# Will this change to a Trainium2 kernel pass its check?

The kernel runs 3 model parts in a row (pythia410, gru, glmedge) on the 8 cores of one Trainium2 chip. It is written with Tile and Bass and kept as a source tree under src/, which a build step joins into one file. The check builds it, runs it in the instruction-level simulator with the race detector on, and compares the outputs with a reference. The source before the change passes.

## The change

~~~diff
--- a/src/common/consts.py
+++ b/src/common/consts.py
@@ -1,6 +1,6 @@
 from src.common.names import ALU, BF16, F32, FAR, P
 def table():
-    return [("ident", (P, P), BF16), ("ones", (P, P), BF16), ("avg", (P, P), BF16), ("mask", (P, 2, P), BF16), ("power", (P, 1), F32)]
+    return [("ident", (P, P), BF16), ("ones", (P, P), BF16), ("avg", (P, P), BF16), ("mask", (P, 2, P), BF16), ("power", (P, 1), F32), ("ident32", (P, P), F32)]
 def make(L, k):
     pool = L.pool
     g = pool.eng
--- a/src/common/norms.py
+++ b/src/common/norms.py
@@ -1,6 +1,20 @@
-from src.common.names import ALU
-def rsqrt(dve, pool, out, v, eps, power):
-    read = dve.mark(dve.eng.tensor_scalar(out, v, eps, None, op0=ALU.add))
-    pool.wait(read)
-    return read, pool.mark(pool.eng.tensor_tensor(out, out, power.to_broadcast(list(out.shape)), op=ALU.pow))
+from src.common.names import ALU, P
+from src.common.pe import chain
+def power(L, k, col, v, eps):
+    dve, pool, n = L.dve, L.pool, v.shape[0]
+    a = dve.mark(dve.eng.tensor_scalar(col, v, eps, None, op0=ALU.add))
+    pool.wait(k.ready, a)
+    return pool.mark(pool.eng.tensor_tensor(col, col, k.power[0:n, :], op=ALU.pow))
+def inverse_root(L, k, ring, tiles, n, eps, col):
+    pe, blocks = L.pe, [(at, min(P, n - at)) for at in range(0, n, P)]
+    bank, done = ring.take(pe), []
+    for j, (at, rows) in enumerate(blocks):
+        v = bank.f32(2)[0:rows, j:j + 1]
+        L.dve.wait(pe.mark(chain(pe, v, [(t[:, at:at + rows], k.avg[:, 0:1]) for t in tiles])))
+        done.append(power(L, k, col[0:rows, j:j + 1], v, eps))
+    yield 0.3
+    pe.wait(*done, k.wide_in)
+    for j, (at, rows) in enumerate(blocks):
+        ins = pe.eng.matmul(bank.f32(n)[:, at:at + rows], col[0:rows, j:j + 1].to_broadcast([rows, P]), k.ident32[0:rows, 0:rows], start=True, stop=True)
+    return bank, pe.mark(ins)
 
--- a/src/glmedge/attend.py
+++ b/src/glmedge/attend.py
@@ -21,9 +21,9 @@
     yield 0.7
     m.s = bank = ring.take(pe)
     s = bank.t[0:BG, 0:257]
-    pe.wait(a, pr)
+    pe.wait(a, pr, k.wide_in)
     for j in range(2):
-        pe.eng.transpose(s[:, j * P:(j + 1) * P], m.sT[:, j, :], m.ident32[:])
+        pe.eng.transpose(s[:, j * P:(j + 1) * P], m.sT[:, j, :], k.ident32[:])
     m.s_in = pe.mark(pe.eng.matmul(s[:, 256:257], m.pr[:].rearrange("p b g -> p (b g)"), m.one[:], start=True, stop=True))
     yield 0.7
 def soft(L, m, k, ring):
--- a/src/glmedge/plan.py
+++ b/src/glmedge/plan.py
@@ -4,9 +4,9 @@
 BG = B * G
 def early():
     return [("wkv", (P, KT, 256), BF16), ("kT", (P, B, 2, P), BF16), ("vc", (P, B, 2, P), BF16), ("kc", (P, 2, 4, 2, P), BF16, (0, 3)), ("csb", (P, 2), BF16),
-            ("csf", (P, 2), F32), ("swap", (P, 64, 2), BF16), ("rt", (P, P), BF16), ("sel", (BG, B), BF16), ("one", (P, 1), F32), ("ident32", (P, P), F32),
+            ("csf", (P, 2), F32), ("swap", (P, 64, 2), BF16), ("rt", (P, P), BF16), ("sel", (BG, B), BF16), ("one", (P, 1), F32),
             ("yg", (P, CORES, 48), BF16), ("y", (P, CORES, B), BF16), ("sqy", (P, CORES, B), BF16), ("h", (P, KT, B), BF16),
-            ("rs", (P, B), F32), ("qkv", (P, 6, B), BF16), ("qT", (P, B, G), BF16), ("kn", (P, B), BF16), ("vn", (B, P), BF16),
+            ("rs", (P, 2), F32), ("root", (P, B), F32), ("qkv", (P, 6, B), BF16), ("qT", (P, B, G), BF16), ("kn", (P, B), BF16), ("vn", (B, P), BF16),
             ("pr", (P, B, G), F32), ("mx", (BG, 2), F32), ("den", (BG, 2), F32),
             ("pn", (BG, B), BF16), ("pT", (P, 2, BG), BF16), ("pnT", (B, BG), BF16),
             ("mixb", (P, G, B), BF16), ("y2T", (P, 2, 48), BF16)]
--- a/src/glmedge/prepare.py
+++ b/src/glmedge/prepare.py
@@ -17,7 +17,6 @@
     dve = L.dve
     e = dve.eng
     dve.wait(*m.cs_in, m.swap_in, k.ready)
-    e.tensor_copy(m.ident32[:], k.ident[:])
     a = dve.mark(e.tensor_copy(m.csf[:], m.csb[:]))
     dve.wait(a)
     a = dve.mark(e.tensor_scalar(m.rt[:], m.swap[:].rearrange("p i r -> p (i r)"), m.csf[:, 1:2], None, op0=ALU.mult))
--- a/src/glmedge/project.py
+++ b/src/glmedge/project.py
@@ -1,5 +1,5 @@
 from src.common.names import ALU, BF16, CORES, P, bass
-from src.common.norms import rsqrt
+from src.common.norms import inverse_root
 from src.common.pe import chain
 from src.glmedge.config import B, EPS, G, KT
 def rms(L, m, v, k, ring, pid, yg_in):
@@ -12,13 +12,12 @@
     for i in range(2):
         ins = dve.eng.tensor_tensor(m.h[:, 8 * i:8 * i + 8, :], m.y[:], v.f32("e_g_a", 8 * i, 8).unsqueeze(2).to_broadcast([P, 8, B]), op=ALU.mult)
     m.h_in = dve.mark(ins)
-    bank = ring.take(pe)
     pe.wait(a)
-    a = pe.mark(chain(pe, bank.f32(B), [(k.avg[:], m.sqy[:, i, :]) for i in range(CORES)]))
-    dve.wait(a)
-    read, m.rs_in = rsqrt(dve, L.pool, m.rs[:], bank.f32(B), EPS, k.power[:])
-    bank.free = (read,)
-    yield 0.3
+    root, r = yield from inverse_root(L, k, ring, [m.sqy[:, i, :] for i in range(CORES)], B, EPS, m.rs)
+    act.wait(r)
+    m.root_in = act.mark(act.eng.copy(m.root[:], root.f32(B)))
+    root.free = (m.root_in,)
+    yield 0.1
 def project(L, m, ring):
     pe, dve = L.pe, L.dve
     bank = ring.take(pe)
@@ -28,8 +27,8 @@
         pe.wait(m.h_in, *(m.wkv_in if c > 3 else m.wq_in))
         a = pe.mark(chain(pe, out[:, c, :], [(w[:, i, :], m.h[:, i, :]) for i in range(KT)]))
         yield 0.45
-    dve.wait(a, m.rs_in)
-    m.qkv_in = dve.mark(dve.eng.tensor_tensor(m.qkv[:], out, m.rs[:].unsqueeze(1).to_broadcast([P, 6, B]), op=ALU.mult))
+    dve.wait(a, m.root_in)
+    m.qkv_in = dve.mark(dve.eng.tensor_tensor(m.qkv[:], out, m.root[:].unsqueeze(1).to_broadcast([P, 6, B]), op=ALU.mult))
     bank.free = (m.qkv_in,)
     yield 0.0
 def rotate(L, m, k, ring):
--- a/src/gru/mlp.py
+++ b/src/gru/mlp.py
@@ -1,5 +1,5 @@
 from src.common.names import ACT, ALU, P
-from src.common.norms import rsqrt
+from src.common.norms import inverse_root
 from src.common.pe import chain, turn
 from src.gru.config import B, EPS, KT
 def project(L, m, v, ring, X, odd, s0, s1):
@@ -7,7 +7,7 @@
     bank = ring.take(pe)
     pe.wait(m.h_in[s1], *m.wo_in)
     done = pe.mark(chain(pe, bank.f32(s1 - s0, B), [(m.wo[:, i, :], m.hT[:, s0 + 1:s1 + 1, i, :]) for i in range(KT)]))
-    x, x1 = odd.rearrange("p c t -> p (c t)")[:, cols], m.rs[:, 0, 0:n]
+    x, x1 = odd.rearrange("p c t -> p (c t)")[:, cols], m.x1[:, 0:n]
     dve.wait(done, v.ready)
     a = dve.mark(dve.eng.scalar_tensor_tensor(m.x1h[:, cols], bank.f32(n), v.f32("g_b_o"), x, op0=ALU.add, op1=ALU.add))
     b = dve.mark(dve.eng.scalar_tensor_tensor(x1, bank.f32(n), v.f32("g_b_o"), x, op0=ALU.add, op1=ALU.add))
@@ -39,21 +39,20 @@
         ins = chain(pe, out[:, u, :], [(m.wup[:, i, u * P:(u + 1) * P], m.cc[:, i, 0:n]) for i in range(KT)])
     done = pe.mark(ins)
     yield 16 * (0.004 + n * 0.00047)
-    other = ring.take(pe)
     pe.wait(m.sq_in)
-    a = pe.mark(chain(pe, other.f32(n), [(k.avg[:], m.sq[:, i, 0:n]) for i in range(KT)]))
-    dve.wait(a)
-    read, r = rsqrt(dve, L.pool, m.rs[:, 1, 0:n], other.f32(n), EPS, k.power[:])
-    other.free = (read,)
+    root, r = yield from inverse_root(L, k, ring, [m.sq[:, i, :] for i in range(KT)], n, EPS, m.rs)
+    act.wait(r, m.x1_in[s0])
+    r = act.mark(act.eng.copy(m.x1[:, 0:n], root.f32(n)))
+    root.free = (r,)
     dve.wait(r, done)
-    a = dve.mark(dve.eng.tensor_tensor(out, out, m.rs[:, 1, 0:n].unsqueeze(1).to_broadcast([P, 2, n]), op=ALU.mult))
+    a = dve.mark(dve.eng.tensor_tensor(out, out, m.x1[:, 0:n].unsqueeze(1).to_broadcast([P, 2, n]), op=ALU.mult))
     act.wait(a, m.hid_sent)
     for u in range(2):
         ins = act.eng.activation(m.hid[:, u * n:u * n + n], out[:, u, :], ACT.Relu, bias=m.bup[:, u:u + 1])
     a = act.mark(ins)
     bank.free = (a,)
     m.hg_in, m.hid_sent = X.hid.gather(m.hg[:, :, 0:2 * n], m.hid[:, 0:2 * n], "R p x -> S p R x", a)
-    yield 8 * (0.004 + n * 0.00047)
+    yield n * 0.0022
 def narrow(L, m, k, ring, X, Q, y1d, s0, s1):
     pe, act, n = L.pe, L.act, (s1 - s0) * B
     blocks = [(at, min(P, n - at)) for at in range(0, n, P)]
--- a/src/gru/plan.py
+++ b/src/gru/plan.py
@@ -7,7 +7,7 @@
             ("wdn", (P, 2 * KT, P), BF16), ("bcol", (P, 3, B), BF16), ("h0", (B, 9, P), BF16), ("hT", (P, STEPS + 1, KT, B), BF16),
             ("th", (P, 2 * B), F32), ("mine", (P, 2, B), BF16), *gates, ("bup", (P, 2), F32),
             ("x1h", (P, STEPS * B), BF16), ("x1l", (P, STEPS * B), BF16), ("xa", (P, KT, MOST), BF16), ("cc", (P, KT, MOST), BF16),
-            ("sq", (P, KT, MOST), BF16), ("rs", (P, 2, MOST), F32), ("hid", (P, 2 * MOST), BF16), ("hg", (P, CORES, 2 * MOST), BF16),
+            ("sq", (P, KT, MOST), BF16), ("x1", (P, MOST), F32), ("rs", (P, 2), F32), ("hid", (P, 2 * MOST), BF16), ("hg", (P, CORES, 2 * MOST), BF16),
             ("brow", (1, P), BF16), ("yT", (P, 48), BF16), ("rows", (P, 2, P), BF16)]
 def place(arena, at):
     t, end = arena.table("g", table(), at)
--- a/src/pythia410/ln.py
+++ b/src/pythia410/ln.py
@@ -1,4 +1,5 @@
 from src.common.names import ALU, BF16, P
+from src.common.norms import power
 from src.common.pe import turn
 from src.pythia410.config import EPS, KT, D
 def norm(L, m, k, ring, X, j):
@@ -11,12 +12,7 @@
     dve.wait(a)
     a = dve.mark(e.bn_aggr(m.mv[0:n, j, :], m.st[0:n, j].rearrange("p a s -> p (a s)")))
     dve.wait(a)
-    a = dve.mark(e.tensor_scalar(m.rs[0:n, j:j + 1], m.mv[0:n, j, 1:2], EPS, None, op0=ALU.add))
-    dve.wait(a)
-    a = dve.mark(e.reciprocal(m.rs[0:n, j:j + 1], m.rs[0:n, j:j + 1]))
-    act.wait(a)
-    a = act.mark(act.eng.sqrt(m.rs[0:n, j:j + 1], m.rs[0:n, j:j + 1]))
-    dve.wait(a)
+    dve.wait(power(L, k, m.rs[0:n, j:j + 1], m.mv[0:n, j, 1:2], EPS))
     a = dve.mark(e.tensor_scalar(m.xh[0:n, j, :], x, m.mv[0:n, j, 0:1], m.rs[0:n, j:j + 1], op0=ALU.subtract, op1=ALU.mult))
     yield 0.0
     bank = ring.take(pe)
@@ -30,9 +26,7 @@
         m.xs_in[c] = act.mark(act.eng.copy(m.xs[:, c], tx[:, :, 32 * i:32 * i + 32]))
     bank.free = (m.xs_in[c],)
     yield 0.3
-def warm(L, m, k, ring):
-    L.act.wait(k.ready)
-    L.act.eng.sqrt(m.mx[:, 0, 0, 0:1], k.ones[:, 0:1])
+def warm(L, k, ring):
     bank = ring.take(L.pe)
     L.pe.wait(k.ready)
     for _ in range(12):
--- a/src/pythia410/plan.py
+++ b/src/pythia410/plan.py
@@ -2,13 +2,13 @@
 from src.common.names import BF16, CORES, F32, P
 from src.pythia410.config import CH, CHUNKS, D, KT, NT, T
 def front():
-    return [("land", (P, 3, CORES, KT, 32), BF16, (0, 3)), ("xT1", (P, KT, CH), BF16, (0, 3)), ("xT0", (P, KT, CH), BF16), ("wqkv", (P, 3, KT, P), BF16), ("wup", (P, KT, 512), BF16), ("xb", (P, 2, 2, CH), BF16), ("sq", (P, 2, 2, CH), BF16), ("tn", (P, 2, 2, CH), BF16)]
+    return [("land", (P, 3, CORES, KT, 32), BF16, (0, 3)), ("xT1", (P, KT, CH), BF16, (0, 3)), ("xT0", (P, KT, CH), BF16), ("wqkv", (P, 3, KT, P), BF16), ("wup", (P, KT, 512), BF16)]
 def back():
     return [("bqkv", (P, 6, 64), F32), ("brow", (1, 3, P), BF16), ("bup", (P, 4), F32), ("bout", (P, 1), F32),
             ("vecb", (P, 38), BF16), ("vec", (P, 38), F32), ("cs", (P, 2, 8, NT), BF16), ("st", (P, 2, 2, 6), F32), ("mv", (P, 2, 2), F32), ("rs", (P, 2), F32), 
             ("fr", (P, 2, 4, 16), F32), ("m4", (P, 2, 4, 4, 8), F32), ("qb", (P, 2, 4, 64), BF16),
             ("wdn", (P, 4, D), BF16), ("wo", (P, D), BF16), ("qk", (66, 4, T), BF16), ("va", (P, NT, 2, 65), BF16),
-            ("mx", (P, 2, 2, 4), F32), ("nm", (P, 2, 2), BF16), ("xs", (P, CHUNKS, KT, 32), BF16, (0, 4)), ("pT", (P, 4, NT, P), BF16, (1, 5)), ("rc", (P, 2, 2), F32),
+            ("mx", (P, 2, 2, 4), F32), ("idle", (P, 1), F32), ("nm", (P, 2, 2), BF16), ("xs", (P, CHUNKS, KT, 32), BF16, (0, 4)), ("pT", (P, 4, NT, P), BF16, (1, 5)), ("rc", (P, 2, 2), F32),
             ("mix", (P, 2, 2, 64), BF16), ("mixT", (P, 2, CH), BF16), ("hid", (P, 2, 4, CH), BF16),
             ("part", (P, CORES, CH), BF16, (1, 5)), ("recv", (P, CORES, CH), BF16),
             ("xc", (P, NT, P), BF16), ("y0T", (P, CH), BF16), ("odd", (P, 4, P), BF16), ("rowsT", (P, 2, P), BF16),
@@ -23,7 +23,7 @@
     m.xT = [m.xT0, m.xT1]
     m.xh_done, m.x_in, m.xs_in, m.land_in, m.xT_in, m.xT_done, m.vec_in = {}, {}, {}, {}, {}, {}, {}
     m.qb_free, m.qk_in, m.v_in, m.nm_in, m.nm_free, m.pT_in, m.pT_free = [None] * 2, {}, {}, {}, [None] * 2, {}, [None] * 4
-    m.mix_free, m.mixT_in, m.mixT_free, m.xb_free, m.hid_in, m.hid_free = [None] * 2, {}, [None] * 2, [None] * 2, {}, [None] * 2
+    m.mix_free, m.mixT_in, m.mixT_free, m.hid_in, m.hid_free = [None] * 2, {}, [None] * 2, {}, [None] * 2
     m.part_in, m.part_sent, m.mix_in, m.recv_in, m.y_read, m.rows_sent, m.xg_in = {}, None, {}, {}, None, (), {}
     return m, mid, end
 
--- a/src/pythia410/prepare.py
+++ b/src/pythia410/prepare.py
@@ -5,6 +5,7 @@
 def constants(L, m, k):
     m.ones_in = L.pool.mark(L.pool.eng.memset(m.va[:, :, :, 64:65], 1.0))
     L.act.wait(k.ready)
+    k.wide_in = L.act.mark(L.act.eng.copy(k.ident32[:], k.ident[:]))
     for h in range(2):
         ins = L.act.eng.copy(m.qk[64:66, 2 + h, :], k.ident[64:66, 64 + h:65 + h].to_broadcast([2, T]))
     m.pick_in = L.act.mark(ins)
@@ -46,7 +47,5 @@
     b = dve.mark(dve.eng.tensor_tensor(m.bup[:], out, m.vec[:, 32:36], op=ALU.add))
     dve.eng.tensor_tensor(m.bout[:], m.vec[:, 36:37], m.vec[:, 37:38], op=ALU.add)
     bank.free = (b,)
-    dve.wait(b)
-    dve.eng.tensor_scalar(m.bup[:], m.bup[:], 0.5, None, op0=ALU.mult)
     m.wup_ready = fold(dve, [m.wup[:, j, :] for j in range(KT)], m.vec[:, 16:16 + KT], a, ready)
 
--- a/src/pythia410/up.py
+++ b/src/pythia410/up.py
@@ -1,35 +1,18 @@
-from math import pi, sqrt
-from src.common.names import ACT, ALU
+from src.common.names import ACT
 from src.common.pe import chain
 from src.pythia410.config import CH, KT
-A = sqrt(2 / pi)
-def up(L, m, ring, c):
-    pe, act, dve = L.pe, L.act, L.dve
+def up(L, m, k, ring, c):
+    pe, act = L.pe, L.act
     for hh in range(2):
         bank = ring.take(pe)
-        s = bank.f32(2, CH)
         pe.wait(m.xT_in[c], m.wup_ready)
         for a in range(2):
-            h = 2 * hh + a
-            ins = chain(pe, s[:, a, :], [(m.wup[:, i, h:512:4], m.xT[c % 2][:, i, :]) for i in range(KT)])
-            if a == 0:
-                yield 1.0
-        done = pe.mark(ins)
-        m.xT_done[c] = done
-        y, q, t = m.xb[:, hh], m.sq[:, hh], m.tn[:, hh]
-        act.wait(done, m.xb_free[hh])
-        for f, o in ((ACT.Identity, y), (ACT.Square, q)):
-            for a in range(2):
-                ins = act.eng.activation(o[:, a, :], s[:, a, :], f, bias=m.bup[:, 2 * hh + a:2 * hh + a + 1], scale=0.5)
-        e = act.mark(ins)
-        bank.free = (e,)
-        dve.wait(e)
-        x = dve.mark(dve.eng.tensor_scalar(q, q, 8 * 0.044715 * A, 2 * A, op0=ALU.mult, op1=ALU.add))
-        dve.wait(x)
-        x = dve.mark(dve.eng.tensor_tensor(q, q, y, op=ALU.mult))
-        act.wait(x)
-        x = act.mark(act.eng.activation(t, q, ACT.Tanh))
-        dve.wait(x, m.hid_free[c % 2])
-        m.xb_free[hh] = m.hid_in[c] = dve.mark(dve.eng.scalar_tensor_tensor(m.hid[:, c % 2, 2 * hh:2 * hh + 2, :], t, 1.0, y, op0=ALU.add, op1=ALU.mult))
-        yield 1.0
+            h, s = 2 * hh + a, bank.f32(2, CH)[:, a, :]
+            m.xT_done[c] = pe.mark(chain(pe, s, [(m.wup[:, i, h:512:4], m.xT[c % 2][:, i, :]) for i in range(KT)]))
+            act.wait(m.xT_done[c], m.hid_free[c % 2])
+            m.hid_in[c] = act.mark(act.eng.activation(m.hid[:, c % 2, h, :], s, ACT.Gelu_apprx_tanh, bias=m.bup[:, h:h + 1]))
+            bank.free = (m.hid_in[c],)
+            if h == 3:
+                act.eng.activation(m.idle[:], k.ones[:, 0:1], ACT.Exp)
+            yield 1.0
 
--- a/src/schedule.py
+++ b/src/schedule.py
@@ -22,10 +22,10 @@
     loads.vectors(p, S, w.pi, 0)
     loads.biases(p, S, w.pi)
     loads.qkv_weights(p, Q, w.pi)
+    loads.angles(p, S, w.pi)
+    loads.vectors(p, S, w.pi, 1)
     loads.up_weights(p, S, w.pi)
-    loads.vectors(p, S, w.pi, 1)
-    loads.angles(p, S, w.pi)
-    warm(L, p, k, ring)
+    warm(L, k, ring)
     run(norm(L, p, k, ring, w.X, 0))
     send(p, w.X, 0)
 def prepares(w):
@@ -51,14 +51,16 @@
     yield from e_prepare.rotation(L, e, k)
 def fronts(w):
     L, p, k, ring = w.L, w.p, w.k, w.ring
-    yield from spread(L, p, 0)
     for c in range(5):
         yield from qkv(L, p, k, ring, c)
-        yield from up(L, p, ring, c)
-        if c < 4:
-            yield from spread(L, p, c + 1)
         for t in (2 * c, 2 * c + 1):
             yield from attend.peaks(L, p, k, ring, t)
+def spreads(w):
+    for c in range(5):
+        yield from spread(w.L, w.p, c)
+def ups(w):
+    for c in range(5):
+        yield from up(w.L, w.p, w.k, w.ring, c)
 def backs(w):
     L, p, k, ring = w.L, w.p, w.k, w.ring
     for c in range(5):
@@ -115,24 +117,27 @@
     e_loads.values(e, S, w.ei)
     yield 0.0
     for q in range(6):
+        if q == 4:
+            e_loads.q_weights(e, S, w.ei, p.xT_in[4], p.xT_done[3])
+            yield 0.0
         e_loads.keys(e, S, w.ei, q)
         if q:
             yield 0.0
-    e_loads.q_weights(e, S, w.ei, p.xT_in[4], p.xT_done[3])
-    yield 0.0
     e_loads.out_weights(e, S, w.ei, p.xT_done[4])
     yield 0.0
 ORDER = (
-    ("PNPPOFPTTFFLNLFF FFFF F FFFF",
-     "FLO BB F BBBB FF BBBB FFBFF F BBBBBBBBB",
-     "FFFF O F BB F L BBBB FF CT BBBB L FFBCFF BBBBBBBBB",
-     "GGGGG F FFFFFFFF FC BB FT GGR KL M BBBBBBBB FF KL BBBB R O FFBCRFFR GGGGG BBBBBBBBB R",
-     "F FFFFFFFF R GGR BB C BBBB KL BBBB KL BBBB GGGR GG BCR BBBBBBBBB R L"),
-    ("FF GG C FF C FFRRFFL GGGGG FFFFFF R FFFFFF R BB EKR GG EEK BBBBBB EEEEE BBBBBB R",),
-    ("R BBBB E B EE BBBB R E BBBBB R E R EE C EEE C R",),
+    ("PNPPOXPTTFFLNLXUUFFUU FFFF",
+     "FLO BB F BBBB UU FF BBBBB UUX BBBBBBBBB",
+     "FFFF O F BB F L BBBB UU FF CT BBBBB UUC L BBBBBBBBB",
+     "GGGGG X FFFFFFFF FC BB FT GGR KL M BBBBBBBB FF KL UU BBBB R O BCUU RR GGGGGR BBBBBBBBB R",
+     "X FFFFFFFF L R GGR BB C BBBB KL BBBB KL BBBB GGGR GG BCR BBBBBBBBB R",
+     "FF R GG C FF UUUU"),
+    ("CL RR GGGGG FFFFFF R FFFFFF R BB EKR EGG RK EEEE BBBBBB EEE BBBBBB RR",
+     "BBBB E B EE BBBB"),
+    ("R E BBBBB RR E R EE C EEE C R",),
 )
 def parts(w):
-    chains = dict(P=prepares(w), N=norm(w.L, w.p, w.k, w.ring, w.X, 1), F=fronts(w), B=backs(w), C=close(w), T=late_sends(w), O=others(w), G=gru_steps(w), R=gru_rows(w),
+    chains = dict(P=prepares(w), N=norm(w.L, w.p, w.k, w.ring, w.X, 1), F=fronts(w), U=ups(w), X=spreads(w), B=backs(w), C=close(w), T=late_sends(w), O=others(w), G=gru_steps(w), R=gru_rows(w),
                   M=g_prepare.mlp(w.L, w.g, w.v, w.ring), K=glm_keys(w), E=glm(w), L=later_loads(w))
     rows = [*w.y0d[0:3], w.y1d[0]], [w.y0d[3], *w.y1d[1:3]], [w.y0d[4], w.y1d[3], w.y2d]
     begin(w)
~~~

## Review

Nothing has been read beyond the diff, which moves ident32 to the shared constants, rewrites the norms and reorders the schedule. This look asks which files make up src/.

~~~text
$ wc -l src/*
    1 src/NAME
  206 src/build.py
   23 src/common/arena.py
   32 src/common/banks.py
   15 src/common/consts.py
   24 src/common/exchange.py
    6 src/common/fold.py
   21 src/common/lanes.py
    8 src/common/names.py
    5 src/common/norms.py
    7 src/common/pe.py
   29 src/common/point.py
   12 src/common/sections.py
   20 src/common/stream.py
   26 src/common/vectors.py
    8 src/common/weave.py
   72 src/glmedge/attend.py
    7 src/glmedge/config.py
   20 src/glmedge/loads.py
   28 src/glmedge/output.py
   23 src/glmedge/plan.py
   39 src/glmedge/prepare.py
   50 src/glmedge/project.py
    8 src/gru/config.py
   16 src/gru/loads.py
   88 src/gru/mlp.py
   17 src/gru/plan.py
   33 src/gru/prepare.py
   40 src/gru/steps.py
   81 src/main.py
   87 src/pythia410/attend.py
   12 src/pythia410/config.py
   22 src/pythia410/down.py
   48 src/pythia410/ln.py
   21 src/pythia410/loads.py
   28 src/pythia410/plan.py
   51 src/pythia410/prepare.py
   32 src/pythia410/qkv.py
   12 src/pythia410/rope.py
   34 src/pythia410/total.py
   34 src/pythia410/up.py
  141 src/schedule.py
 1487 total
~~~

The listing gave the source files. This look asks how src/common/banks.py hands out and recycles banks.

~~~text
$ cat -n src/common/banks.py | sed -n '1,32p'
1	from src.common.names import F32, P
2	class Bank:
3	    def __init__(self, tensor):
4	        self.t, self.free = tensor, ()
5	    def f32(self, *shape):
6	        return self._view(self.t[:, :], shape)
7	    def bf16(self, dtype, *shape):
8	        return self._view(self.t[:, :].bitcast(dtype), shape)
9	    @staticmethod
10	    def _view(ap, shape):
11	        n = 1
12	        for k in shape:
13	            n *= k
14	        ap = ap[:, 0:n]
15	        if len(shape) == 1:
16	            return ap
17	        names = " ".join(f"d{i}" for i in range(len(shape)))
18	        return ap.rearrange(f"p ({names}) -> p {names}", **{f"d{i}": k for i, k in enumerate(shape)})
19	class Ring:
20	    def __init__(self, banks):
21	        self.banks, self.k = banks, 0
22	    def take(self, pe):
23	        for _ in self.banks:
24	            bank = self.banks[self.k % len(self.banks)]
25	            self.k += 1
26	            if bank.free is not None:
27	                pe.wait(*bank.free)
28	                bank.free = None
29	                return bank
30	        raise RuntimeError("every bank is held")
31	def all_banks(nc, stack):
32	    return [Bank(stack.enter_context(nc.psum_tensor(f"bank{k}", [P, 512], F32))) for k in range(8)]
~~~

Ring.take skips a bank whose free is None. This look asks how src/common/weave.py treats each letter, blanks and the end of a chain.

~~~text
$ cat -n src/common/weave.py | sed -n '1,8p'
1	def run(*stages):
2	    for s in stages:
3	        for _ in s:
4	            pass
5	def play(chains, *lines):
6	    for letter in "".join(lines).replace(" ", ""):
7	        if next(chains[letter], None) is None:
8	            raise ValueError(f"no piece of {letter} is left")
~~~

play takes one step of a chain per ORDER letter. Hazards under question: x1 rewritten by ACT in gru, bank reuse in the norm. This look asks which marks guard x1, rs and sq in src/gru/mlp.py.

~~~text
$ cat -n src/gru/mlp.py | sed -n '1,70p'
1	from src.common.names import ACT, ALU, P
2	from src.common.norms import rsqrt
3	from src.common.pe import chain, turn
4	from src.gru.config import B, EPS, KT
5	def project(L, m, v, ring, X, odd, s0, s1):
6	    pe, dve, n, cols = L.pe, L.dve, (s1 - s0) * B, slice(s0 * B, s1 * B)
7	    bank = ring.take(pe)
8	    pe.wait(m.h_in[s1], *m.wo_in)
9	    done = pe.mark(chain(pe, bank.f32(s1 - s0, B), [(m.wo[:, i, :], m.hT[:, s0 + 1:s1 + 1, i, :]) for i in range(KT)]))
10	    x, x1 = odd.rearrange("p c t -> p (c t)")[:, cols], m.rs[:, 0, 0:n]
11	    dve.wait(done, v.ready)
12	    a = dve.mark(dve.eng.scalar_tensor_tensor(m.x1h[:, cols], bank.f32(n), v.f32("g_b_o"), x, op0=ALU.add, op1=ALU.add))
13	    b = dve.mark(dve.eng.scalar_tensor_tensor(x1, bank.f32(n), v.f32("g_b_o"), x, op0=ALU.add, op1=ALU.add))
14	    bank.free = (b,)
15	    dve.wait(b)
16	    m.x1_in[s0] = dve.mark(dve.eng.tensor_tensor(m.x1l[:, cols], x1, m.x1h[:, cols], op=ALU.subtract))
17	    m.xa_in, _ = X.x1.gather(m.xa[:, :, 0:n], m.x1h[:, cols], "R p t -> S p R t", a)
18	    yield 8 * (0.004 + n * 0.00047)
19	def center(L, m, k, ring, s0, s1):
20	    pe, act, dve, n = L.pe, L.act, L.dve, (s1 - s0) * B
21	    bank = ring.take(pe)
22	    pe.wait(m.xa_in, k.ready)
23	    a = pe.mark(chain(pe, bank.f32(n), [(k.avg[:], m.xa[:, i, 0:n]) for i in range(KT)]))
24	    dve.wait(a)
25	    m.c_in = []
26	    for half in (slice(0, KT // 2), slice(KT // 2, KT)):
27	        c = m.cc[:, half, 0:n]
28	        m.c_in.append(dve.mark(dve.eng.tensor_tensor(c, m.xa[:, half, 0:n], bank.f32(n).unsqueeze(1).to_broadcast([P, KT // 2, n]), op=ALU.subtract)))
29	        act.wait(m.c_in[-1])
30	        m.sq_in = act.mark(act.eng.square(m.sq[:, half, 0:n], c))
31	    bank.free = (m.c_in[-1],)
32	    yield 8 * (0.004 + n * 0.00047)
33	def widen(L, m, k, ring, X, s0, s1):
34	    pe, act, dve, n = L.pe, L.act, L.dve, (s1 - s0) * B
35	    bank = ring.take(pe)
36	    pe.wait(*m.c_in, m.wup_ready)
37	    out = bank.f32(2, n)
38	    for u in range(2):
39	        ins = chain(pe, out[:, u, :], [(m.wup[:, i, u * P:(u + 1) * P], m.cc[:, i, 0:n]) for i in range(KT)])
40	    done = pe.mark(ins)
41	    yield 16 * (0.004 + n * 0.00047)
42	    other = ring.take(pe)
43	    pe.wait(m.sq_in)
44	    a = pe.mark(chain(pe, other.f32(n), [(k.avg[:], m.sq[:, i, 0:n]) for i in range(KT)]))
45	    dve.wait(a)
46	    read, r = rsqrt(dve, L.pool, m.rs[:, 1, 0:n], other.f32(n), EPS, k.power[:])
47	    other.free = (read,)
48	    dve.wait(r, done)
49	    a = dve.mark(dve.eng.tensor_tensor(out, out, m.rs[:, 1, 0:n].unsqueeze(1).to_broadcast([P, 2, n]), op=ALU.mult))
50	    act.wait(a, m.hid_sent)
51	    for u in range(2):
52	        ins = act.eng.activation(m.hid[:, u * n:u * n + n], out[:, u, :], ACT.Relu, bias=m.bup[:, u:u + 1])
53	    a = act.mark(ins)
54	    bank.free = (a,)
55	    m.hg_in, m.hid_sent = X.hid.gather(m.hg[:, :, 0:2 * n], m.hid[:, 0:2 * n], "R p x -> S p R x", a)
56	    yield 8 * (0.004 + n * 0.00047)
57	def narrow(L, m, k, ring, X, Q, y1d, s0, s1):
58	    pe, act, n = L.pe, L.act, (s1 - s0) * B
59	    blocks = [(at, min(P, n - at)) for at in range(0, n, P)]
60	    bank = ring.take(pe)
61	    out = [bank.f32(2, P)[0:rows, j, :] for j, (_, rows) in enumerate(blocks)]
62	    pe.wait(m.x1_in[s0], m.brow_in, k.ready, *m.wdn_in)
63	    for j, (at, rows) in enumerate(blocks):
64	        t = slice(s0 * B + at, s0 * B + at + rows)
65	        chain(pe, out[j], [(k.ones[0:1, 0:rows], m.brow[:]), (m.x1h[:, t], k.ident[:]), (m.x1l[:, t], k.ident[:])], first=(j == 0), last=False)
66	    pe.wait(m.hg_in)
67	    for j, (at, rows) in reversed(list(enumerate(blocks))):
68	        a = pe.mark(chain(pe, out[j], [(m.hg[:, i // 2, i % 2 * n + at:i % 2 * n + at + rows], m.wdn[:, i, :]) for i in range(2 * KT)], first=False, last=(j == 0)))
69	    act.wait(a, *m.rows_sent)
70	    for j, (_, rows) in enumerate(blocks):
~~~

Every U pair is adjacent. Open: ACT reading half a bank in up while PE starts the other half. What do the docs say on PSUM zero regions?

~~~text
$ grep -rnE 'zero.?region|pending.?zero|accumulation group|2 ?KB|same bank|same PSUM|bank (collision|conflict)' docs
(library or docs, not printed)
~~~

Open is the concurrent read and start in one PSUM bank. This look asks which lines name the changed tiles, x1_in, B, CH and GROUPS.

~~~text
$ grep -rnE 'ident32|rsqrt|m\.rs\b|m\.tn|m\.xb\b|m\.root|m\.x1\b|x1_in|pe, act|act, dve|MOST|GROUPS|^B,|^KT|EPS|^B =|BG|^D|CH\b.*=' src
src/main.py:30:    w.y1d = [block(nc, w, 1, outs[1][64 * a:64 * b, :]) for a, b in g_config.GROUPS]
src/gru/config.py:2:STEPS, B, KT = 8, 64, 8
src/gru/config.py:3:GROUPS = ((0, 1), (1, 3), (3, 5), (5, 8))
src/gru/config.py:4:MOST = 192
src/gru/config.py:5:EPS = 1e-5
src/gru/mlp.py:2:from src.common.norms import rsqrt
src/gru/mlp.py:4:from src.gru.config import B, EPS, KT
src/gru/mlp.py:10:    x, x1 = odd.rearrange("p c t -> p (c t)")[:, cols], m.rs[:, 0, 0:n]
src/gru/mlp.py:16:    m.x1_in[s0] = dve.mark(dve.eng.tensor_tensor(m.x1l[:, cols], x1, m.x1h[:, cols], op=ALU.subtract))
src/gru/mlp.py:20:    pe, act, dve, n = L.pe, L.act, L.dve, (s1 - s0) * B
src/gru/mlp.py:34:    pe, act, dve, n = L.pe, L.act, L.dve, (s1 - s0) * B
src/gru/mlp.py:46:    read, r = rsqrt(dve, L.pool, m.rs[:, 1, 0:n], other.f32(n), EPS, k.power[:])
src/gru/mlp.py:49:    a = dve.mark(dve.eng.tensor_tensor(out, out, m.rs[:, 1, 0:n].unsqueeze(1).to_broadcast([P, 2, n]), op=ALU.mult))
src/gru/mlp.py:58:    pe, act, n = L.pe, L.act, (s1 - s0) * B
src/gru/mlp.py:62:    pe.wait(m.x1_in[s0], m.brow_in, k.ready, *m.wdn_in)
src/gru/plan.py:3:from src.gru.config import B, KT, MOST, STEPS
src/gru/plan.py:7:            ("wdn", (P, 2 * KT, P), BF16), ("bcol", (P, 3, B), BF16), ("h0", (B, 9, P), BF16), ("hT", (P, STEPS + 1, KT, B), BF16),
src/gru/plan.py:9:            ("x1h", (P, STEPS * B), BF16), ("x1l", (P, STEPS * B), BF16), ("xa", (P, KT, MOST), BF16), ("cc", (P, KT, MOST), BF16),
src/gru/plan.py:10:            ("sq", (P, KT, MOST), BF16), ("rs", (P, 2, MOST), F32), ("hid", (P, 2 * MOST), BF16), ("hg", (P, CORES, 2 * MOST), BF16),
src/gru/plan.py:16:    m.hid_sent, m.rows_sent, m.x1_in = None, (), {}
src/gru/steps.py:14:    pe, act, dve = L.pe, L.act, L.dve
src/schedule.py:11:from src.gru.config import GROUPS
src/schedule.py:84:    for n, (s0, s1) in enumerate(GROUPS):
src/common/norms.py:2:def rsqrt(dve, pool, out, v, eps, power):
src/pythia410/down.py:5:    pe, act, r = L.pe, L.act, c % 2
src/pythia410/config.py:4:CH = 256
src/pythia410/config.py:6:EPS, SCALE = 1e-5, 0.125
src/pythia410/total.py:5:    pe, act, dve = L.pe, L.act, L.dve
src/pythia410/total.py:16:        o = dve.mark(dve.eng.tensor_scalar(m.odd[:, c, :], s[:, 1:CH:2], m.bout[:], None, op0=ALU.add))
src/pythia410/ln.py:3:from src.pythia410.config import EPS, KT, D
src/pythia410/ln.py:5:    pe, act, dve = L.pe, L.act, L.dve
src/pythia410/ln.py:14:    a = dve.mark(e.tensor_scalar(m.rs[0:n, j:j + 1], m.mv[0:n, j, 1:2], EPS, None, op0=ALU.add))
src/pythia410/ln.py:16:    a = dve.mark(e.reciprocal(m.rs[0:n, j:j + 1], m.rs[0:n, j:j + 1]))
src/pythia410/ln.py:18:    a = act.mark(act.eng.sqrt(m.rs[0:n, j:j + 1], m.rs[0:n, j:j + 1]))
src/pythia410/ln.py:20:    a = dve.mark(e.tensor_scalar(m.xh[0:n, j, :], x, m.mv[0:n, j, 0:1], m.rs[0:n, j:j + 1], op0=ALU.subtract, op1=ALU.mult))
src/pythia410/up.py:7:    pe, act, dve = L.pe, L.act, L.dve
src/pythia410/up.py:19:        y, q, t = m.xb[:, hh], m.sq[:, hh], m.tn[:, hh]
src/pythia410/attend.py:30:    pe, act, j, ts = L.pe, L.act, t % 2, slice(t * P, (t + 1) * P)
src/pythia410/attend.py:40:    pe, act, ts = L.pe, L.act, slice(t * P, (t + 1) * P)
src/pythia410/qkv.py:6:    pe, act, dve = L.pe, L.act, L.dve
(65 lines in all)
~~~

The grep showed GROUPS of sizes 1, 2, 2 and 3 steps with B 64, so n is 64, 128, 128 and 192. docs/trainium-docs/memories/02-psum.md lines 169 and 183 were pointed to as the group check and the bank collision. This look asks what the simulator of the check does when one engine reads a bank while PE writes its other half.

~~~text
$ cat -n docs/trainium-docs/memories/02-psum.md | sed -n '152,220p'
(library or docs, not printed)
~~~

Line 206 of 02-psum.md states the detector enforces order per bank and quadrant, whatever the bytes. This look asks where the library names that conflict and whether anything switches it off or narrows it to bytes.

~~~text
$ grep -rnE 'PsumBankConflict|BankConflict|bank_conflict|psum_bank|bank x quadrant|bank × quadrant' lib/concourse
(library or docs, not printed)
~~~

In up, two pieces share one bank; this look asks how src/common/pe.py, read whole, builds chain and turn and whether either adds a wait.

~~~text
$ grep -rnE '^.*$' src/common/pe.py
1:def chain(pe, out, pairs, first=True, last=True):
2:    for i, (w, x) in enumerate(pairs):
3:        ins = pe.eng.matmul(out, w, x, start=(first and i == 0), stop=(last and i == len(pairs) - 1))
4:    return ins
5:def turn(pe, out, in_, ident):
6:    n = in_.shape[0]
7:    return pe.eng.transpose(out, in_, ident[0:n, 0:n])
~~~

pe.py adds no wait. The grep in the library pointed to race_detector.pyi line 44; this look asks what that class reports and when it is raised.

~~~text
$ cat -n lib/concourse/race_detector.pyi | sed -n '1,80p'
(library or docs, not printed)
~~~

No wait was seen between the two up pieces. This look asks whether the PE lane gains any wait from hid_in or from ACT elsewhere, by listing the pe.wait lines of src/pythia410.

~~~text
$ grep -rnE 'pe\.wait\(' src/pythia410
src/pythia410/down.py:9:        pe.wait(m.mixT_in[c], m.hid_in[c], *m.wdn_in)
src/pythia410/total.py:8:    pe.wait(m.xc_in, m.recv_in[c])
src/pythia410/total.py:24:    pe.wait(y)
src/pythia410/ln.py:23:    pe.wait(a, k.ready)
src/pythia410/ln.py:37:    L.pe.wait(k.ready)
src/pythia410/up.py:11:        pe.wait(m.xT_in[c], m.wup_ready)
src/pythia410/prepare.py:14:    pe.wait(k.ready, *m.csr_in)
src/pythia410/prepare.py:28:    pe.wait(k.ready, *m.vec_in[0], *m.wqkv_in, *m.brow_in)
src/pythia410/prepare.py:40:    pe.wait(*m.vec_in[1], *m.wup_in)
src/pythia410/attend.py:13:            pe.wait(m.qk_in[t])
src/pythia410/attend.py:32:    pe.wait(m.nm_in[t])
src/pythia410/attend.py:47:            pe.wait(m.nm_in[t], m.pick_in)
src/pythia410/attend.py:63:        pe.wait(m.pT_in[slot], m.v_in[t], m.ones_in)
src/pythia410/attend.py:81:        pe.wait(m.mix_in[2 * c + j])
src/pythia410/qkv.py:11:        pe.wait(m.xT_in[c], m.wqkv_ready)
src/pythia410/qkv.py:24:        pe.wait(*ready[j])
~~~

The last look showed that no pe.wait in src/pythia410 stands between two halves of up, and the class at race_detector.pyi line 44 covers, among other things, two engines that use one PSUM bank inside the same 32-partition quadrant without an order between them, whatever their bytes. What does the check report on the changed kernel?

## Verdict

1. The change merges the GELU into ACT. In the new up, PE fills half a=0 of a bank, ACT reads it, and PE fills half a=1 of that same bank (2 x 256 x 4 = 2048 bytes, one bank).
2. Before, up.py lines 17 to 24 marked done after both halves, and ACT read after it.
3. Now act.wait orders the ACT read of half 0 behind PE chain 0. The pair of U letters is adjacent in each place of ORDER, so PE chain 1 follows with no pe.wait, and pe.py lines 1 to 4 add none. The ACT read of half 0 and the PE write of half 1 are unordered. race_detector.pyi lines 44 to 49 and 02-psum.md line 206 report this per bank and quadrant, bytes irrelevant.
4. inverse_root has the same fault for n = 192 (GROUPS (5, 8), B = 64): PE writes column 1 while DVE reads column 0.
5. Closed: Ring.take cannot reuse the bank inside a pair. x1: ACT waits x1_in, set by the x1l subtraction. ident32: PE waits wide_in.
6. The bank conflict weighs most, and is a data race.

Forecast: data race.

## The check

~~~text
tile_stack_pythia410_gru_glmedge.py: 40 modules, 1314 lines
E   concourse.bass_interp.WorkerRaceCondition: Worker process crashed during simulation: 1 (exit code 1), 2 (exit code 1), 3 (exit code 1), 4 (exit code 1), 5 (exit code 1), 6 (exit code 1), 7 (exit code 1), 8 (exit code 1)
E   Worker 1 raised bass_rust.PsumBankConflict: PSUM bank conflict (core 0): Activation READ(bank2) and the earlier PE WRITE(bank2) both use PSUM bank 2, partitions 0-31, and nothing orders them: the earlier instruction is PE instruction #117 and engine Activation is only synchronized with PE instructions through #109. Two engines may not access one 2048-byte PSUM bank within the same 32-partition quadrant at the same time, reads included and whether or not their bytes overlap (here partitions 0-127 on PE and 0-127 on Activation): the bank is one single-ported RAM per partition and the hardware does not arbitrate. On trn2 the NEFF runs to completion and NRT reports TRAINIUM_NC_ERROR_TYPE_PSUM_COLLISION (NRT_EXEC_COMPLETED_WITH_ERR, code 1004), a colliding read can return corrupted data and a colliding Activation or DVE write is mostly dropped; measured for every pairing of a PE write, an Activation read or write and a DVE read or write in one block, clean across quadrants and across banks. Order the two with a semaphore wait, or put them on different banks. (neuron-cc's scheduler fen
E   Prior Instruction I-562 :  PE Matmult out=[dt.float32@bank2_set+256:[[512, 128], [1, 256]]] in=[dt.bfloat16@timed_kernel/p_xT0_112_set+1792:[[2048, 128], [1, 256]], dt.bfloat16@timed_kernel/p_wup_114_set+3585:[[4096, 128], [4, 128]]] start_tensor_calc=False stop_tensor_calc=True tile_size=(128, 128) tile_position=(0, 0)  update:S[lane_pe]++1 layer=timed_kernel
E   Current Instruction I-554 : ACT Activation wait:S[lane_pe]>=9 out=[dt.bfloat16@timed_kernel/p_hid_140_set:[[2048, 128], [1, 256]]] in=[dt.float32@bank2_set:[[512, 128], [1, 256]], dt.float32@timed_kernel/p_bup_117_set:[[4, 128], [1, 1]], 1, 0] func=ActivationFunctionType.Gelu_apprx_tanh  update:S[lane_act]++1 layer=timed_kernel
E   Prior WRITE AP: PhysicalAccessPattern(ap=[[512, 128], [1, 256]], offset=256, dtype=dt.float32, dynamic_ap_info=None, memref='bank2', memsetref='bank2_set', shape_register=None, bass_ap=None)
E   Current READ AP: PhysicalAccessPattern(ap=[[512, 128], [1, 256]], offset=0, dtype=dt.float32, dynamic_ap_info=None, memref='bank2', memsetref='bank2_set', shape_register=None, bass_ap=None)
E   Prior Instruction Traceback:
E     File "test_sim_stack_pythia410_gru_glmedge.py", line 1161, in test_tile_stack_pythia410_gru_glmedge
E       _rtest()
E     File "test_sim_stack_pythia410_gru_glmedge.py", line 867, in test_tile_stack_pythia410_gru_glmedge
E       _ret = tile_stack_pythia410_gru_glmedge_kernel(tc, ins, outs)
E     File "src/main.py:44, in tile_stack_pythia410_gru_glmedge_kernel
E       store(tc, w, schedule__parts(w), tensors)
E     File "src/main.py:63, in store
E       rows = next(parts)
E     File "src/schedule.py:145, in schedule__parts
E       common_weave__play(chains, *lines)
E     File "src/common/weave.py:7, in common_weave__play
E       if next(chains[letter], None) is None:
E     File "src/schedule.py:63, in schedule__ups
E       yield from pythia410_up__up(w.L, w.p, w.k, w.ring, c)
E     File "src/pythia410/up.py:11, in pythia410_up__up
E       m.xT_done[c] = pe.mark(common_pe__chain(pe, s, [(m.wup[:, i, h:512:4], m.xT[c % 2][:, i, :]) for i in range(pythia410_config__KT)]))
E     File "src/common/pe.py:3, in common_pe__chain
E       ins = pe.eng.matmul(out, w, x, start=(first and i == 0), stop=(last and i == len(pairs) - 1))
E   Current Instruction Traceback:
E     File "test_sim_stack_pythia410_gru_glmedge.py", line 1161, in test_tile_stack_pythia410_gru_glmedge
E       _rtest()
E     File "test_sim_stack_pythia410_gru_glmedge.py", line 867, in test_tile_stack_pythia410_gru_glmedge
E       _ret = tile_stack_pythia410_gru_glmedge_kernel(tc, ins, outs)
E     File "src/main.py:44, in tile_stack_pythia410_gru_glmedge_kernel
E       store(tc, w, schedule__parts(w), tensors)
E     File "src/main.py:63, in store
E       rows = next(parts)
E     File "src/schedule.py:145, in schedule__parts
E       common_weave__play(chains, *lines)
E     File "src/common/weave.py:7, in common_weave__play
E       if next(chains[letter], None) is None:
E     File "src/schedule.py:63, in schedule__ups
E       yield from pythia410_up__up(w.L, w.p, w.k, w.ring, c)
E     File "src/pythia410/up.py:13, in pythia410_up__up
E       m.hid_in[c] = act.mark(act.eng.activation(m.hid[:, c % 2, h, :], s, common_names__ACT.Gelu_apprx_tanh, bias=m.bup[:, h:h + 1]))
E   (The other workers' errors are in this exception's `raised`, and on stderr.)
1 failed
~~~

## Finding the cause

The output confirmed a PsumBankConflict on bank 2: ACT I-554 reads half 0 while PE I-562 writes half 1, both from up.py. Will the check pass when each half takes a bank of its own and inverse_root reads after its last chain?

The message names ACT I-554, which reads bank2 at offset 0 (up.py line 13), and PE I-562, which writes bank2 at offset 256 (up.py line 11). ACT waits for lane_pe at 9, the mark of half a=0, and the next PE chain, half a=1 of the same bank, carries no wait on ACT. Before the change, both halves were marked by done before ACT read. The changed lines of up.py that set it off are the mark, the act.wait and the ACT read placed after each half; the bank taken once per hh was shared by both halves before the change too. The same pattern stands in inverse_root of norms.py: for n = 192 in gru, two blocks, DVE reads column 0 of the bank while PE starts column 1, with nothing that orders them.

~~~diff
--- a/src/common/norms.py
+++ b/src/common/norms.py
@@ -10,8 +10,10 @@
     bank, done = ring.take(pe), []
     for j, (at, rows) in enumerate(blocks):
         v = bank.f32(2)[0:rows, j:j + 1]
-        L.dve.wait(pe.mark(chain(pe, v, [(t[:, at:at + rows], k.avg[:, 0:1]) for t in tiles])))
-        done.append(power(L, k, col[0:rows, j:j + 1], v, eps))
+        a = pe.mark(chain(pe, v, [(t[:, at:at + rows], k.avg[:, 0:1]) for t in tiles]))
+    L.dve.wait(a)
+    for j, (at, rows) in enumerate(blocks):
+        done.append(power(L, k, col[0:rows, j:j + 1], bank.f32(2)[0:rows, j:j + 1], eps))
     yield 0.3
     pe.wait(*done, k.wide_in)
     for j, (at, rows) in enumerate(blocks):
--- a/src/pythia410/up.py
+++ b/src/pythia410/up.py
@@ -4,10 +4,10 @@
 def up(L, m, k, ring, c):
     pe, act = L.pe, L.act
     for hh in range(2):
-        bank = ring.take(pe)
         pe.wait(m.xT_in[c], m.wup_ready)
         for a in range(2):
-            h, s = 2 * hh + a, bank.f32(2, CH)[:, a, :]
+            bank = ring.take(pe)
+            h, s = 2 * hh + a, bank.f32(CH)
             m.xT_done[c] = pe.mark(chain(pe, s, [(m.wup[:, i, h:512:4], m.xT[c % 2][:, i, :]) for i in range(KT)]))
             act.wait(m.xT_done[c], m.hid_free[c % 2])
             m.hid_in[c] = act.mark(act.eng.activation(m.hid[:, c % 2, h, :], s, ACT.Gelu_apprx_tanh, bias=m.bup[:, h:h + 1]))
~~~

The check likely passes. Each ACT read in up then has a bank that PE refills only behind the free mark in Ring.take, and DVE reads the sums of inverse_root behind the last PE chain. A further fault in the new norm code is less likely.

~~~text
tile_stack_pythia410_gru_glmedge.py: 40 modules, 1316 lines
Relative error of output 0 in the simulator: 3.566e-03
Relative error of output 1 in the simulator: 4.819e-03
Relative error of output 2 in the simulator: 5.914e-03
1 passed
~~~

The fix was run again with one part left out at a time (lines of the changed kernel):
- src/common/norms.py:13: needed; without it: E   concourse.bass_interp.WorkerRaceCondition: Worker process crashed during simulation: 1 (exit code 1), 2 (exit code 1), 3 (exit code 1), 4 (exit code 1), 5 (exit code 1), 6 (exit code 1), 7 (exit c
- src/pythia410/up.py:7: needed; without it: E   RuntimeError: every bank is held
- src/pythia410/up.py:10: needed; without it: E   NameError: name 'bank' is not defined

## Why

In the changed src/pythia410/up.py both halves of a pair lay in one bank: ACT waited for the mark of half a=0, and the PE chain for half a=1 followed with no wait on ACT. The first run bears it out: PsumBankConflict on bank 2, where ACT I-554 read offset 0, PE I-562 wrote offset 256, and nothing ordered them. inverse_root in src/common/norms.py had a like gap at n = 192, between DVE and PE; with that part of the patch alone left out the run ended in WorkerRaceCondition, but its printed line is cut before any bank or engine is named.

In these runs, an ACT read of one half of a bank unordered with the PE write of the other half failed, while a read behind both chains, as in up before the change, or a bank for each half, as in the patched up, held.

Read before the verdict: src/common/banks.py:1-32, src/common/weave.py:1-8, src/gru/mlp.py:1-70, docs/trainium-docs/memories/02-psum.md:152-220, lib/concourse/race_detector.pyi:1-80.
